# Will this change to a Trainium2 kernel pass its check?

The kernel runs 3 model parts in a row (whispd, granmoe, helium) on the 8 cores of one Trainium2 chip. It is written with Tile and Bass and kept as a source tree under src/, which a build step joins into one file. The check builds it, runs it in the instruction-level simulator with the race detector on, and compares the outputs with a reference. The source before the change passes.

## The change

~~~diff
--- a/src/common/consts.py
+++ b/src/common/consts.py
@@ -4,6 +4,8 @@
 def emit(k):
     t, dve, pool, d = k.t, k.dve, k.pool, k.sem("consts.dve")
     dve.memset(t.ident[:], 0.0)
+    dve.memset(t.seat[0:96], 0.0)
+    dve.memset(t.seat[96:97], 1.0)
     dve.memset(t.mask[:, 0:192], 0.0)
     dve.memset(t.mask[:, 192:288], HIDDEN)
     dve.memset(t.mask_t[:, 0:2, :], 0.0)
@@ -17,7 +19,7 @@
         last = dve.memset(tensor[64:128], value)
     last.then_inc(d, 1)
     wait(k, pool, ("consts.dve", 1))
-    selects = ((t.ident[:], NE, 1, 128), (t.mask[:, 96:192], GE, 1, 96), (t.mask_t[:, 1, :], GE, -1, 96))
+    selects = ((t.ident[:], NE, 1, 128), (t.mask[:, 96:192], GE, 1, 96), (t.mask_t[:, 1, :], GE, -1, 96), (t.seat[0:96], NE, 1, 96))
     for step, (out, op, sign, n) in enumerate(selects):
         wait(k, pool, ("consts.pool", step))
         fill = 1.0 if op == NE else HIDDEN
--- a/src/common/plan.py
+++ b/src/common/plan.py
@@ -2,6 +2,7 @@
 from src.common.kinds import BF16
 PLACES, END = lay("consts", 0, [
     ("ident", [128, 128], BF16),
+    ("seat", [97, 96], BF16),
     ("ones", [1, 192], BF16),
     ("quarter", [1, 96], BF16),
     ("mask", [96, 288], BF16),
--- a/src/schedule.py
+++ b/src/schedule.py
@@ -26,7 +26,9 @@
     k.locate()
     vectors.fetch(k, k.pool, "keys", loads.group(k, "keys"))
     consts.emit(k)
+    consts.below_keys(k, 0, 3)
     vectors.fetch(k, k.pool, "values", loads.group(k, "values"))
+    vectors.fetch(k, k.pool, "out", loads.below_x(k))
     exchange.meet(k)
     for name in ("cross", "mlp"):
         vectors.fetch(k, k.pool, name, loads.group(k, name))
@@ -50,22 +52,24 @@
     norms.turn_in(k)
     cross_kv.product_keys(k, 0, index)
     cross_kv.keys_copied(k, 0)
+    consts.below_keys(k, 3, 8)
     cross_kv.product_values(k, 0, index)
     cross_kv.values_copied(k, 0)
     qkv.queries(k, index)
     qkv.keys(k, index)
-    qkv.values(k, index)
+    cross_kv.turned(k, 1, index)
+    cross_kv.lifted(k, 1)
     self_attn.scores(k)
     self_attn.maxima(k)
-    consts.below_keys(k, 0, 3)
+    consts.below_keys(k, 8, 12)
+    qkv.values(k, index)
     self_attn.rows(k)
     biases.values(k)
     self_attn.shift(k)
-    cross_kv.turned(k, 1, index)
-    cross_kv.lifted(k, 1)
     self_attn.mix(k)
-    warm.spin(k, 8, bank=2)
+    cross_kv.product_keys(k, 1, index)
     self_attn.turned(k)
+    cross_kv.keys_copied(k, 1)
     out_proj.gather(k, "heads", t.mix_t, t.mix_all, ("self.dve", 7))
     source_tiles(k, index)
     out_proj.project(k, "heads", index, "wo", 2, t.mix_all)
@@ -73,32 +77,29 @@
     for i in range(1, 4):
         cross_kv.turned(k, i + 1, index)
         cross_kv.lifted(k, i + 1)
-        cross_kv.product_keys(k, i, index)
-        cross_kv.keys_copied(k, i)
+        if i > 1:
+            cross_kv.product_keys(k, i, index)
+            cross_kv.keys_copied(k, i)
         cross_kv.product_values(k, i, index)
         cross_kv.values_copied(k, i)
-        if i == 1:
-            consts.below_keys(k, 3, 7)
-        if i == 2:
-            out_proj.seed_x(k, index)
     cross_kv.turned(k, 5, index)
     cross_kv.lifted(k, 5)
     cross_kv.piece(k, 0)
-    consts.below_keys(k, 7, 12)
+    out_proj.seed_x(k, index)
+    cross_q.seed(k)
     norms.other_gains(k)
 def cross_attention(k, index):
     t = k.t
     cross_kv.product_keys(k, 4, index)
     cross_kv.product_values(k, 4, index)
-    cross_q.seed(k)
+    cross_kv.product_keys(k, 5, index)
     norms.before_cross(k)
     cross_kv.keys_copied(k, 4)
+    cross_kv.keys_copied(k, 5)
     cross_kv.values_copied(k, 4)
-    cross_kv.product_keys(k, 5, index)
+    cross_kv.product_values(k, 5, index)
+    cross_kv.values_copied(k, 5)
     cross_q.emit(k, index)
-    cross_kv.product_values(k, 5, index)
-    cross_kv.keys_copied(k, 5)
-    cross_kv.values_copied(k, 5)
     cross_kv.piece(k, 1)
     cross_attn.emit(k, lambda: out_proj.seed_bias(k))
     cross_attn.finish(k)
--- a/src/whispd/biases.py
+++ b/src/whispd/biases.py
@@ -15,7 +15,7 @@
         dve.tensor_copy(out=t.k_bias[some, :, heads], in_=by_head[some, :, heads]).then_inc(k.sem("bias.dve"), 1)
 def values(k):
     t, bank = k.t, k.ps[1]
-    wait(k, k.pe, ("vec.values", 48))
+    wait(k, k.pe, ("vec.values", 32))
     for n, first in enumerate((B_CV, B_V)):
         last = row(k.pe, bank[:, 192 * n : 192 * n + 192], t.ones[0:1, 0:128], t.rows[0:1, first : first + 192], opens=n == 0)
     last.then_inc(k.sem("bias.pe"), 1)
--- a/src/whispd/config.py
+++ b/src/whispd/config.py
@@ -3,7 +3,7 @@
 WIDE = E + 1
 TILES = 12
 B_Q, B_K, B_V, B_CQ, B_CK, B_CV = (192 * i for i in range(6))
-B_O, B_CO, B_DOWN, B_UP = (1152 + 768 * i for i in range(4))
+B_CO, B_DOWN, B_UP = (1152 + 768 * i for i in range(3))
 GAIN_A, BIAS_A, GAIN_C, BIAS_C, GAIN_M, BIAS_M = (6 * i for i in range(6))
 SPEC = {
     "whispd_mem": ("core_a", None),
--- a/src/whispd/loads.py
+++ b/src/whispd/loads.py
@@ -2,7 +2,7 @@
 from src.common.vectors import as_row, by_partition
 from src.whispd import config as c
 GAINS = {"g_a": c.GAIN_A, "b_a": c.BIAS_A, "g_c": c.GAIN_C, "b_c": c.BIAS_C, "g_m": c.GAIN_M, "b_m": c.BIAS_M}
-ROWS = {"b_q": c.B_Q, "b_k": c.B_K, "b_v": c.B_V, "b_o": c.B_O, "b_ck": c.B_CK, "b_cv": c.B_CV, "b_cq": c.B_CQ, "b_co": c.B_CO, "b_up": c.B_UP, "b_down": c.B_DOWN}
+ROWS = {"b_q": c.B_Q, "b_k": c.B_K, "b_v": c.B_V, "b_ck": c.B_CK, "b_cv": c.B_CV, "b_cq": c.B_CQ, "b_co": c.B_CO, "b_up": c.B_UP, "b_down": c.B_DOWN}
 def vector(k, name):
     src = k.ins["whispd_" + name]
     if name in GAINS:
@@ -11,12 +11,14 @@
 GROUPS = {
     "gain": ("g_a", "b_a"),
     "keys": ("b_q", "b_ck", "b_k"),
-    "values": ("b_cv", "b_v", "b_o"),
+    "values": ("b_cv", "b_v"),
     "cross": ("g_c", "b_c", "b_cq"),
     "mlp": ("b_co", "g_m", "b_m", "b_up", "b_down"),
 }
 def group(k, name):
     return [vector(k, v) for v in GROUPS[name]]
+def below_x(k):
+    return [(k.t.x[96:97, i, :], as_row(k.ins["whispd_b_o"][:])) for i in range(2)]
 def _rows(k, dst, name, pieces=1, after=(), trickle=False):
     w, src, n = getattr(k.t, dst), k.ins["whispd_" + name].rearrange("(p c) n -> p c n", c=6), 6 // pieces
     return [Load(f"{dst}.{i}", w[:, n * i : n * i + n, :], src[:, n * i : n * i + n, :], after if i == 0 else (), trickle) for i in range(pieces)]
@@ -26,14 +28,15 @@
     down = [Load(f"wdown.{m}", k.t.wdown[:, m, :], down[:, m, :], trickle=True) for m in range(6)]
     mem = [Load(f"mem.{a}", k.t.mem[:, a:b, :], mem[:, a:b, :]) for a, b in ((0, 1), (1, 3), (3, 6))]
     return [
-        Load("x", k.t.x[:], k.ins["whispd_x"].rearrange("(p r) d -> r p d", p=2)),
+        Load("x", k.t.x[0:96], k.ins["whispd_x"].rearrange("(p r) d -> r p d", p=2)),
         mem[0],
         *_rows(k, "wck", "w_ck"),
         *_rows(k, "wcv", "w_cv"),
         *_rows(k, "wq", "w_q"),
         *_rows(k, "wk", "w_k"),
+        mem[1],
         *_rows(k, "wv", "w_v"),
-        *mem[1:],
+        mem[2],
         *_rows(k, "wo", "w_o", 2),
         *_rows(k, "wcq", "w_cq"),
         *_rows(k, "wco", "w_co", 6, trickle=True),
--- a/src/whispd/norms.py
+++ b/src/whispd/norms.py
@@ -6,7 +6,7 @@
 def _of(k, first):
     return k.t.gains[:, first : first + 6]
 def _tiles(k):
-    return [[(k.t.x[:, i, lo : lo + 384], lo, []) for lo in (0, 384)] for i in range(2)]
+    return [[(k.t.x[0:96, i, lo : lo + 384], lo, []) for lo in (0, 384)] for i in range(2)]
 def statistics(k, index):
     need(k, k.dve, index, "x")
     prenorm.statistics(k, "ln_a", _tiles(k))
--- a/src/whispd/out_proj.py
+++ b/src/whispd/out_proj.py
@@ -3,16 +3,14 @@
 from src.common.matmul import chain, row
 from src.common.order import wait
 from src.common.stream import need
-from src.whispd.config import B_CO, B_O, ROWS
+from src.whispd.config import B_CO, ROWS
 HALVES = ((0, 0, 512), (1, 512, 768))
 def seed_x(k, index):
     need(k, k.pe, index, "x")
-    wait(k, k.pe, ("vec.values", 48), ("bias.dve", 3), ("kv.vals", 1))
+    wait(k, k.pe, ("vec.out", 32), ("consts.pool", 4), ("bias.dve", 3), ("kv.vals", 1))
     x = k.t.x[:].rearrange("q p d -> q (p d)")
     for bank, lo, hi in HALVES:
-        out = k.ps[bank][0:ROWS, 0 : hi - lo]
-        chain(k.pe, out, [(k.t.ident[0:ROWS, 0:ROWS], x[:, ds(k.at.pe_half + lo, hi - lo)])], opens=True)
-        row(k.pe, out, k.t.ones[0:1, 0:96], k.t.rows[0:1, B_O + lo : B_O + hi])
+        chain(k.pe, k.ps[bank][0:ROWS, 0 : hi - lo], [(k.t.seat[:], x[:, ds(k.at.pe_half + lo, hi - lo)])], opens=True)
 def seed_bias(k):
     wait(k, k.pe, ("vec.mlp", 80), ("ln_c.dve", 5), ("ln_c.act", 3))
     for bank, lo, hi in HALVES:
--- a/src/whispd/plan.py
+++ b/src/whispd/plan.py
@@ -15,14 +15,14 @@
     ("wdown", [128, 6, 768], BF16),
 ])
 CONSTS, CONSTS_END = lay("consts", shared.END, [
-    ("rows", [1, 4224], BF16),
+    ("rows", [1, 3456], BF16),
     ("gains_in", [128, 36], BF16),
     ("gains", [128, 36], F32),
     ("k_bias", [128, 2, 3], F32),
     ("v_bias", [128, 2, 192], BF16),
 ])
 STATE, STATE_END = lay("state", 0, [
-    ("x", [96, 2, 768], BF16),
+    ("x", [97, 2, 768], BF16),
     ("xn", [96, 2, 768], BF16),
     ("h_t", [128, 6, 192], BF16),
     ("ln_stats", [96, 2, 2, 6], F32),
~~~

## Review

The diff reorders several steps in src/schedule.py, among them product_keys(k, 1) and the values projection. Which calls, in which order, stand around these hunks in the unchanged schedule?

~~~text
$ cat -n src/schedule.py | sed -n '1,80p'
1	from src.common import consts, exchange, stream, tables, vectors, warm
2	from src.common.order import wait
3	from src.granmoe import combine, experts, fold
4	from src.granmoe import loads as granmoe_loads
5	from src.granmoe import tokens as granmoe_tokens
6	from src.helium import attend, cache, output
7	from src.helium import loads as helium_loads
8	from src.helium import qkv as helium_qkv
9	from src.helium import tokens as helium_tokens
10	from src.whispd import biases, cross_attn, cross_kv, cross_q, handover, loads, mlp, norms, out_proj, qkv, self_attn
11	NORM = 18
12	def emit(k):
13	    early, late = granmoe_loads.weights(k)
14	    every = loads.weights(k) + early + helium_loads.caches(k) + late + helium_loads.weights(k)
15	    index = {load.name: i for i, load in enumerate(every)}
16	    enter(k, every)
17	    whispd(k, index)
18	    granmoe(k, index)
19	    helium(k, index)
20	    settle(k)
21	def enter(k, every):
22	    stream.issue(k, every, 0, 1)
23	    vectors.fetch(k, k.sp, "gain", loads.group(k, "gain"))
24	    stream.issue(k, every, 1)
25	    tables.logs(k)
26	    k.locate()
27	    vectors.fetch(k, k.pool, "keys", loads.group(k, "keys"))
28	    consts.emit(k)
29	    vectors.fetch(k, k.pool, "values", loads.group(k, "values"))
30	    exchange.meet(k)
31	    for name in ("cross", "mlp"):
32	        vectors.fetch(k, k.pool, name, loads.group(k, name))
33	    vectors.fetch(k, k.pool, "granmoe", granmoe_loads.vectors(k))
34	    vectors.fetch(k, k.pool, "helium", helium_loads.vectors(k))
35	def whispd(k, index):
36	    self_attention(k, index)
37	    cross_attention(k, index)
38	    feed_forward(k, index)
39	def self_attention(k, index):
40	    t = k.t
41	    wait(k, k.pe, ("consts.pool", 1), ("consts.dve", 2))
42	    warm.spin(k, 30, bank=3)
43	    norms.statistics(k, index)
44	    norms.normalize(k)
45	    cross_kv.turned(k, 0, index)
46	    cross_kv.lifted(k, 0)
47	    norms.first_gains(k)
48	    qkv.seed(k)
49	    biases.keys(k)
50	    norms.turn_in(k)
51	    cross_kv.product_keys(k, 0, index)
52	    cross_kv.keys_copied(k, 0)
53	    cross_kv.product_values(k, 0, index)
54	    cross_kv.values_copied(k, 0)
55	    qkv.queries(k, index)
56	    qkv.keys(k, index)
57	    qkv.values(k, index)
58	    self_attn.scores(k)
59	    self_attn.maxima(k)
60	    consts.below_keys(k, 0, 3)
61	    self_attn.rows(k)
62	    biases.values(k)
63	    self_attn.shift(k)
64	    cross_kv.turned(k, 1, index)
65	    cross_kv.lifted(k, 1)
66	    self_attn.mix(k)
67	    warm.spin(k, 8, bank=2)
68	    self_attn.turned(k)
69	    out_proj.gather(k, "heads", t.mix_t, t.mix_all, ("self.dve", 7))
70	    source_tiles(k, index)
71	    out_proj.project(k, "heads", index, "wo", 2, t.mix_all)
72	def source_tiles(k, index):
73	    for i in range(1, 4):
74	        cross_kv.turned(k, i + 1, index)
75	        cross_kv.lifted(k, i + 1)
76	        cross_kv.product_keys(k, i, index)
77	        cross_kv.keys_copied(k, i)
78	        cross_kv.product_values(k, i, index)
79	        cross_kv.values_copied(k, i)
80	        if i == 1:
~~~

The result gave the order: lines 45-80 of src/schedule.py call cross_kv.turned, lifted, product_keys, keys_copied and the value pair between self-attention steps. The diff moves product_keys(k, 1) before self_attn.turned and product_keys(k, 5) before keys_copied(k, 4). Which PSUM banks do the functions of cross_kv use, and which waits and increments guard them?

~~~text
$ cat -n src/whispd/cross_kv.py | sed -n '1,70p'
1	from src.common import exchange
2	from src.common.matmul import chain
3	from src.common.order import wait
4	from src.common.stream import need
5	from src.common.transpose import turn
6	from src.whispd import biases
7	from src.whispd.config import E, HEADS, WIDE
8	from src.whispd.qkv import pair_and_third
9	OWN = 6
10	PIECES = ((0, 4), (4, 6))
11	KEYS = (6, 5)
12	VALUES = (0, 2, 3, 2, 7, 7)
13	def values(t, i):
14	    return t.values_c[:, i, 0 : HEADS * WIDE].rearrange("p (h e) -> p h e", h=HEADS)
15	def turned(k, i, index):
16	    t = k.t
17	    need(k, k.pe, index, f"mem.{(0, 1, 1, 3, 3, 3)[i]}")
18	    wait(k, k.pe, ("kv.mem_t", i))
19	    turn(k.pe, [(k.pb[7][:, c * 128 : c * 128 + 128], t.mem[:, i, c:768:6]) for c in range(6)], t.ident).then_inc(k.sem("kv.turned"), 1)
20	def lifted(k, i):
21	    t = k.t
22	    wait(k, k.act, ("kv.turned", i + 1), ("kv.pv", max(i - 1, 0)))
23	    k.act.copy(out=t.mem_t[:, i % 2], in_=k.pb[7][:, 0:768].rearrange("p (c r) -> p c r", c=6)).then_inc(k.sem("kv.mem_t"), 1)
24	def product_keys(k, i, index):
25	    t, ps, mem_t = k.t, k.ps[KEYS[i % 2]], k.t.mem_t[:, i % 2]
26	    if i == 0:
27	        need(k, k.pe, index, "wck.0")
28	        wait(k, k.pe, ("bias.dve", 2))
29	    wait(k, k.pe, ("kv.keys", max(2 * i - 2, 0)), ("kv.mem_t", i + 1))
30	    for n, (out, cols) in enumerate(pair_and_third(ps, 128)):
31	        last = chain(k.pe, out, [(t.wck[:, c, cols], mem_t[:, c, :]) for c in range(6)], opens=n == 0)
32	    last.then_inc(k.sem("kv.pk"), 1)
33	def product_values(k, i, index):
34	    t, mem_t = k.t, k.t.mem_t[:, i % 2]
35	    if i == 0:
36	        need(k, k.pe, index, "wcv.0")
37	    wait(k, k.pe, ("kv.vals", 5 if i == 5 else max(i - 1, 0)), ("kv.mem_t", 6 if i == 4 else i + 1))
38	    chain(k.pe, k.ps[VALUES[i]][:, 0:192], [(mem_t[:, c, :], t.wcv[:, c, :]) for c in range(6)], opens=True).then_inc(k.sem("kv.pv"), 1)
39	def keys_copied(k, i):
40	    wait(k, k.dve, ("kv.pk", i + 1), ("bias.dve", 2))
41	    biases.keys_out(k, k.t.keys_c[0:E, i], k.ps[KEYS[i % 2]], 0, 128, k.sem("kv.keys"))
42	def values_copied(k, i):
43	    wait(k, k.act, ("kv.pv", i + 1))
44	    by_head = k.ps[VALUES[i]][:, 0:192].rearrange("r (h e) -> r h e", h=HEADS)
45	    k.act.copy(out=values(k.t, i)[:, :, 0:E], in_=by_head).then_inc(k.sem("kv.vals"), 1)
46	def piece(k, n):
47	    t, (lo, hi) = k.t, PIECES[n]
48	    wait(k, k.pool, ("kv.keys", 2 * hi), ("kv.vals", hi))
49	    flat = lambda ap: ap.rearrange("p i h e -> p (i h e)")
50	    exchange.across_halves(k, f"kv.in{n}", [
51	        (flat(t.keys_c[0:E, OWN + lo : OWN + hi]), flat(t.keys_c[0:E, lo:hi])),
52	        tuple(t.values_c[:, a + lo : a + hi].rearrange("p i w -> p (i w)") for a in (OWN, 0)),
53	    ])
~~~

product_keys(k, 1) writes bank 5 (KEYS[1]) with waits for kv.keys 0 and kv.mem_t 2 alone; turned writes bank 7; values go to banks 0, 2, 3, 2, 7, 7. Open hazards: a live self-attention tile in bank 5 or 7, and bank 2 without warm.spin. Which banks and semaphores does src/whispd/self_attn.py use around the moved calls?

~~~text
$ cat -n src/whispd/self_attn.py | sed -n '1,62p'
1	from src.common import softmax
2	from src.common.kinds import ds
3	from src.common.matmul import chain
4	from src.common.order import wait
5	from src.common.transpose import turn
6	from src.whispd.config import E, HEADS, ROWS, SCALE, WIDE
7	SHIFTED = (4, 2)
8	def scores(k):
9	    t, ps, pe = k.t, k.ps, k.pe
10	    ident = t.ident[0:ROWS, 0:ROWS]
11	    wait(k, pe, ("consts.pool", 3), ("consts.dve", 3), ("qkv.act", 2), ("qkv.dve", 2))
12	    for bank, heads in ((4, (0, 1)), (2, (2,))):
13	        n = len(heads)
14	        wide = t.mask[:, ds(k.at.pe_mask, 192)].rearrange("q (o r) -> q o r", o=1).broadcast_to([ROWS, n, 192])
15	        chain(pe, ps[bank][0:ROWS, 0 : n * 192].rearrange("q (h r) -> q h r", h=n), [(ident, wide)], opens=True)
16	        for i, h in enumerate(heads):
17	            last = chain(pe, ps[bank][0:ROWS, i * 192 : i * 192 + 192], [(t.queries[:, h, :], t.keys[:, h, :])])
18	        last.then_inc(k.sem("self.pe"), 1)
19	def maxima(k):
20	    t, ps = k.t, k.ps
21	    done, dve = k.sem("self.pe"), k.sem("self.dve")
22	    k.dve.wait_ge(done, 1)
23	    softmax.negated_max(k.dve, t.neg[:, 0:2], ps[4][0:ROWS, 0:384].rearrange("q (h r) -> q h r", h=2)).then_inc(dve, 1)
24	    k.dve.wait_ge(done, 2)
25	    softmax.negated_max(k.dve, t.neg[:, 2:3], ps[2][0:ROWS, 0:192]).then_inc(dve, 1)
26	def rows(k):
27	    t, ps, pe = k.t, k.ps, k.pe
28	    done = k.sem("self.pe")
29	    wait(k, pe, ("self.dve", 2))
30	    for h in range(HEADS):
31	        last = softmax.max_row(pe, ps[5][E : E + 1, h * 96 : h * 96 + 96], t.neg[:, h : h + 1], t.ident)
32	    last.then_inc(done, 1)
33	    k.act.wait_ge(done, 3)
34	    k.act.copy(out=t.queries[E : E + 1], in_=ps[5][E : E + 1, 0:288].rearrange("e (h q) -> e h q", h=3)).then_inc(k.sem("self.act"), 1)
35	def shift(k):
36	    t, ps, pe = k.t, k.ps, k.pe
37	    done = k.sem("self.pe")
38	    strip = t.mask_t[:].rearrange("r j q -> r (j q)")
39	    for j, bank in enumerate(SHIFTED):
40	        hidden = strip[:, ds(k.at.pe_mask + 96 * j, 96)].rearrange("r (o q) -> r o q", o=1).broadcast_to([ROWS, HEADS, 96])
41	        chain(pe, ps[bank][0:ROWS, 0:288].rearrange("r (h q) -> r h q", h=3), [(t.ident[0:ROWS, 0:ROWS], hidden)], opens=True)
42	    wait(k, pe, ("self.act", 1))
43	    for j, bank in enumerate(SHIFTED):
44	        for h in range(HEADS):
45	            last = chain(pe, ps[bank][0:ROWS, h * 96 : h * 96 + 96], [(t.keys[:, h, j * 96 : j * 96 + 96], t.queries[:, h, :])])
46	        last.then_inc(done, 1)
47	        k.act.wait_ge(done, 4 + j)
48	        softmax.weights(k.act, t.probs[:, j, :], ps[bank][0:ROWS, 0:288], SCALE).then_inc(k.sem("self.act"), 1)
49	def mix(k):
50	    t, ps, pe = k.t, k.ps, k.pe
51	    done = k.sem("self.pe")
52	    wait(k, pe, ("qkv.act", 3))
53	    for j in range(2):
54	        wait(k, pe, ("self.act", 2 + j))
55	        for h in range(HEADS):
56	            last = chain(pe, ps[5][0:ROWS, h * WIDE : h * WIDE + WIDE], [(t.probs[:, j, h * 96 : h * 96 + 96], t.values[:, j, h, :])], opens=j == 0 and h == 0)
57	    last.then_inc(done, 1)
58	    wait(k, k.dve, ("self.pe", 6), ("bias.dve", 3))
59	    mixed = ps[5][0:ROWS, 0 : HEADS * WIDE].rearrange("q (h e) -> q h e", h=HEADS)
60	    softmax.divide(k.dve, t.mixed[:].rearrange("q (h e) -> q h e", h=HEADS), mixed, t.inverse[:], k.sem("self.dve"), 2, t.v_bias[0:ROWS, 1, :])
61	def turned(k):
62	    t, done = k.t, k.sem("self.pe")
~~~

src/whispd/self_attn.py line 56 writes bank 5 in mix, and lines 58-60 let DVE read that bank in divide once self.pe is 6. The moved product_keys(k, 1) writes bank 5 right after mix, and no wait of product_keys names self.dve. Lines 1-60 do not show turned's waits. Which semaphore does turned wait for?

~~~text
$ cat -n src/whispd/self_attn.py | sed -n '56,80p'
56	            last = chain(pe, ps[5][0:ROWS, h * WIDE : h * WIDE + WIDE], [(t.probs[:, j, h * 96 : h * 96 + 96], t.values[:, j, h, :])], opens=j == 0 and h == 0)
57	    last.then_inc(done, 1)
58	    wait(k, k.dve, ("self.pe", 6), ("bias.dve", 3))
59	    mixed = ps[5][0:ROWS, 0 : HEADS * WIDE].rearrange("q (h e) -> q h e", h=HEADS)
60	    softmax.divide(k.dve, t.mixed[:].rearrange("q (h e) -> q h e", h=HEADS), mixed, t.inverse[:], k.sem("self.dve"), 2, t.v_bias[0:ROWS, 1, :])
61	def turned(k):
62	    t, done = k.t, k.sem("self.pe")
63	    wait(k, k.pe, ("self.dve", 6))
64	    turn(k.pe, [(k.pb[4][0:32, j * 96 : j * 96 + 96], t.mixed[:, j:192:6]) for j in range(6)], t.ident).then_inc(done, 1)
65	    k.dve.wait_ge(done, 7)
66	    k.dve.tensor_copy(out=t.mix_t[:], in_=k.pb[4][0:32, 0:576]).then_inc(k.sem("self.dve"), 1)
~~~

The lines before do not settle in which instructions divide reads bank 5; self_attn.py line 60 passes mixed to softmax.divide. Which engine and which instructions of divide read the bank, and does it hold any handshake with PE besides the semaphore self.dve?

~~~text
$ cat -n src/common/softmax.py | sed -n '1,40p'
1	from src.common.kinds import ADD, FN, FREE, MAX, MUL
2	def negated_max(dve, out, scores):
3	    return dve.tensor_reduce(out=out, in_=scores, axis=FREE, op=MAX, negate=True)
4	def max_row(pe, out, negated, ident):
5	    rows = negated.shape[0]
6	    return pe.matmul(out, lhsT=negated, rhs=ident[0:rows, 0:rows], start=True, stop=True, skip_group_check=True)
7	def weights(act, out, shifted, scale):
8	    return act.activation(out=out, in_=shifted, func=FN.Exp, scale=scale)
9	def divide(dve, out, mixed, inverse, sem, at, bias):
10	    rows, heads, wide = mixed.shape
11	    e = wide - 1
12	    dve.reciprocal(out=inverse, in_=mixed[:, :, e]).then_inc(sem, 1)
13	    dve.wait_ge(sem, at + 1)
14	    for h in range(heads):
15	        dve.scalar_tensor_tensor(out=out[:, h, :], in0=mixed[:, h, 0:e], scalar=inverse[:, h : h + 1], in1=bias[:, e * h : e * h + e], op0=MUL, op1=ADD).then_inc(sem, 1)
~~~

divide reads bank 5 on DVE in four instructions (softmax.py lines 12-15), and PE meets self.dve 6 only in turned, line 63. A doubt is left: whether wait or chain adds an order of its own. Where do the functions wait, chain and need, and consts.below_keys, bias.dve and kv.mem_t stand in src?

~~~text
$ grep -rnE 'def (wait|chain|row|need|below_keys|opens|turn)\b|wait_ge|"(bias\.dve|kv\.mem_t|kv\.keys|consts\.pool|consts\.below|consts\.dve)"' src
src/schedule.py:41:    wait(k, k.pe, ("consts.pool", 1), ("consts.dve", 2))
src/common/transpose.py:1:def turn(pe, blocks, ident):
src/common/stream.py:8:    engine.wait_ge(slot(k, i), 16 * (i // RING + 1))
src/common/stream.py:12:            k.sp.wait_ge(k.sem(name), count)
src/common/stream.py:19:def need(k, engine, index, name):
src/common/order.py:1:def wait(k, engine, *conditions):
src/common/order.py:3:        engine.wait_ge(k.sem(name), count)
src/common/consts.py:5:    t, dve, pool, d = k.t, k.dve, k.pool, k.sem("consts.dve")
src/common/consts.py:19:    wait(k, pool, ("consts.dve", 1))
src/common/consts.py:22:        wait(k, pool, ("consts.pool", step))
src/common/consts.py:24:        pool.affine_select(out=out, in_=out, compare_op=op, fill=fill, base=0, pattern=[[-sign, n]], channel_multiplier=sign).then_inc(k.sem("consts.pool"), 1)
src/common/consts.py:25:def below_keys(k, lo, hi):
src/common/consts.py:26:    k.dve.memset(k.t.keys_c[64:128, lo:hi], 1.0).then_inc(k.sem("consts.below"), hi - lo)
src/common/consts.py:28:    t, dve, d = k.t, k.dve, k.sem("consts.dve")
src/common/matmul.py:1:def chain(pe, out, pairs, opens=False):
src/common/matmul.py:6:def row(pe, out, ones, bias, opens=False):
src/common/exchange.py:31:    engine.wait_ge(k.sem(name), count)
src/common/exchange.py:34:        engine.wait_ge(k.sem(name + ".left"), count)
src/common/exchange.py:47:            k.pool.wait_ge(k.sem("blank"), i)
src/common/exchange.py:49:            k.pool.wait_ge(k.sem("blank"), i + 1)
src/common/softmax.py:13:    dve.wait_ge(sem, at + 1)
src/common/prenorm.py:11:        k.dve.wait_ge(d, 3 * i + 2)
src/common/prenorm.py:18:    k.act.wait_ge(a, 2 * i + 1)
src/common/prenorm.py:23:        k.dve.wait_ge(k.sem(name + ".act"), 2 * i + 2)
src/common/prenorm.py:30:    k.dve.wait_ge(k.sem(name + ".act"), 2)
src/common/prenorm.py:44:    k.dve.wait_ge(k.sem(name + ".pe"), 1)
src/common/prenorm.py:48:    k.act.wait_ge(k.sem(name + ".pe"), 2)
src/common/prenorm.py:58:    engine.wait_ge(k.sem(name + (".lo" if c < 3 else ".hi")), c % 3 + 1)
src/whispd/cross_attn.py:17:        wait(k, k.pe, *(((("cq.act", 2), ("kv.keys", 8), ("consts.below", 12)), (("kv.keys", 12),), ())[j]))
src/whispd/cross_attn.py:23:    k.dve.wait_ge(k.sem("cross.s"), n + 1)
src/whispd/cross_attn.py:27:        k.dve.wait_ge(k.sem("cross.max"), n + 1)
src/whispd/cross_attn.py:35:    k.act.wait_ge(k.sem("cross.r"), h + 1)
src/whispd/cross_attn.py:45:    k.act.wait_ge(k.sem("cross.st"), u + 1)
src/whispd/cross_q.py:20:    k.act.wait_ge(k.sem("cq.pe"), 1)
src/whispd/cross_kv.py:18:    wait(k, k.pe, ("kv.mem_t", i))
src/whispd/cross_kv.py:23:    k.act.copy(out=t.mem_t[:, i % 2], in_=k.pb[7][:, 0:768].rearrange("p (c r) -> p c r", c=6)).then_inc(k.sem("kv.mem_t"), 1)
src/whispd/cross_kv.py:28:        wait(k, k.pe, ("bias.dve", 2))
src/whispd/cross_kv.py:29:    wait(k, k.pe, ("kv.keys", max(2 * i - 2, 0)), ("kv.mem_t", i + 1))
src/whispd/cross_kv.py:37:    wait(k, k.pe, ("kv.vals", 5 if i == 5 else max(i - 1, 0)), ("kv.mem_t", 6 if i == 4 else i + 1))
src/whispd/cross_kv.py:40:    wait(k, k.dve, ("kv.pk", i + 1), ("bias.dve", 2))
(66 lines in all)
~~~

The chain with opens comes from src/common/matmul.py, named in the imports of cross_kv.py. Does chain contain any wait or only matmuls with start and stop flags?

~~~text
$ cat -n src/common/matmul.py | sed -n '1,40p'
1	def chain(pe, out, pairs, opens=False):
2	    last = None
3	    for i, (lhs_t, rhs) in enumerate(pairs):
4	        last = pe.matmul(out, lhsT=lhs_t, rhs=rhs, start=opens and i == 0, stop=i == len(pairs) - 1, skip_group_check=True)
5	    return last
6	def row(pe, out, ones, bias, opens=False):
7	    return chain(pe, out, [(ones, bias)], opens)
8	def split(width, piece=512):
9	    return [(a, min(width, a + piece)) for a in range(0, width, piece)]
~~~

The memsets of seat and the fourth select of the diff belong to src/common/consts.py, which also defines below_keys; its moved calls stand in src/schedule.py. Which counts do emit and below_keys raise and wait for, and can the new fourth select or the earlier below_keys mix counts with another waiter?

~~~text
$ cat -n src/common/consts.py | sed -n '1,50p'
1	from src.common.kinds import ADD, FREE, GE, NE
2	from src.common.order import wait
3	HIDDEN = -float(2**100)
4	def emit(k):
5	    t, dve, pool, d = k.t, k.dve, k.pool, k.sem("consts.dve")
6	    dve.memset(t.ident[:], 0.0)
7	    dve.memset(t.mask[:, 0:192], 0.0)
8	    dve.memset(t.mask[:, 192:288], HIDDEN)
9	    dve.memset(t.mask_t[:, 0:2, :], 0.0)
10	    dve.memset(t.mask_t[:, 2, :], HIDDEN).then_inc(d, 1)
11	    dve.memset(t.ones_col[:], 1.0)
12	    dve.memset(t.quarter[:], 0.25)
13	    dve.memset(t.ones[:], 1.0).then_inc(d, 1)
14	    dve.memset(t.values[:, :, :, 64], 1.0)
15	    dve.memset(t.values_c[:, 0:6, 64:208], 1.0)
16	    for tensor, value in ((t.keys, 1.0), (t.queries, 0.0), (t.queries_c, 0.0)):
17	        last = dve.memset(tensor[64:128], value)
18	    last.then_inc(d, 1)
19	    wait(k, pool, ("consts.dve", 1))
20	    selects = ((t.ident[:], NE, 1, 128), (t.mask[:, 96:192], GE, 1, 96), (t.mask_t[:, 1, :], GE, -1, 96))
21	    for step, (out, op, sign, n) in enumerate(selects):
22	        wait(k, pool, ("consts.pool", step))
23	        fill = 1.0 if op == NE else HIDDEN
24	        pool.affine_select(out=out, in_=out, compare_op=op, fill=fill, base=0, pattern=[[-sign, n]], channel_multiplier=sign).then_inc(k.sem("consts.pool"), 1)
25	def below_keys(k, lo, hi):
26	    k.dve.memset(k.t.keys_c[64:128, lo:hi], 1.0).then_inc(k.sem("consts.below"), hi - lo)
27	def emit_folds(k):
28	    t, dve, d = k.t, k.dve, k.sem("consts.dve")
29	    with k.nc.allow_low_precision(reason="sums of one 1 and zeros"):
30	        for out, rows, n in ((t.fold24, 96, 24), (t.fold16, 128, 16), (t.fold3, 24, 3)):
31	            copies = t.ident[0:rows, 0:rows].rearrange("r (c i) -> r i c", i=n)
32	            dve.tensor_reduce(out=out[:], in_=copies, axis=FREE, op=ADD).then_inc(d, 1)
33	        dve.tensor_tensor(out=t.batch[:], in0=t.ident[0:64, 0:24], in1=t.ident[0:64, 32:56], op=ADD).then_inc(d, 1)
~~~

chain holds matmuls alone, product_keys line 29 waits only for kv.keys and kv.mem_t, and consts.emit raises consts.pool once per select, so counts 1 to 3 keep their meaning and seat is the fourth. The diff also moves qkv.values(k, index) behind scores. Which bank does src/whispd/qkv.py use for values, and which waits guard it?

~~~text
$ cat -n src/whispd/qkv.py | sed -n '1,60p'
1	from src.common.kinds import ds
2	from src.common.matmul import chain, row
3	from src.common.order import wait
4	from src.common.prenorm import ORDER, ready
5	from src.common.stream import need
6	from src.whispd import biases
7	from src.whispd.config import B_Q, E, ROWS
8	def pair_and_third(bank, n):
9	    return ((bank[:, 0:n], slice(0, 2 * E)), (bank[0:E, n : 2 * n], slice(2 * E, 3 * E)))
10	def seed(k):
11	    wait(k, k.pe, ("vec.keys", 48))
12	    for i, (out, cols) in enumerate(pair_and_third(k.ps[4], ROWS)):
13	        row(k.pe, out, k.t.rows[0:1, B_Q + cols.start : B_Q + cols.stop], k.t.ones[0:1, 0:ROWS], opens=i == 0)
14	def queries(k, index):
15	    t, act, bank = k.t, k.sem("qkv.act"), k.ps[4]
16	    need(k, k.pe, index, "wq.0")
17	    mine = ds(k.at.pe_rows, ROWS)
18	    for out, cols in pair_and_third(bank, ROWS):
19	        for c in ORDER:
20	            if cols.start == 0:
21	                ready(k, k.pe, "ln_a", c)
22	            last = chain(k.pe, out, [(t.wq[:, c, cols], t.h_t[:, c, mine])])
23	    last.then_inc(k.sem("qkv.pe"), 1)
24	    k.act.wait_ge(k.sem("qkv.pe"), 1)
25	    k.act.copy(out=t.queries[0:E, 0:3:2, :], in_=bank[0:E, 0 : 2 * ROWS].rearrange("e (h q) -> e h q", h=2)).then_inc(act, 1)
26	    k.act.copy(out=t.queries[0:E, 1, :], in_=bank[E : 2 * E, 0:ROWS]).then_inc(act, 1)
27	def keys(k, index):
28	    t, pe = k.t, k.pe
29	    need(k, pe, index, "wk.0")
30	    for i, (out, cols) in enumerate(pair_and_third(k.ps[2], 2 * ROWS)):
31	        last = chain(pe, out, [(t.wk[:, c, cols], t.h_t[:, c, :]) for c in range(6)], opens=i == 0)
32	    last.then_inc(k.sem("qkv.pe"), 1)
33	    wait(k, k.dve, ("qkv.pe", 2), ("bias.dve", 2))
34	    biases.keys_out(k, t.keys[0:E], k.ps[2], 1, 2 * ROWS, k.sem("qkv.dve"))
35	def values(k, index):
36	    t, pe, bank = k.t, k.pe, k.ps[3]
37	    need(k, pe, index, "wv.0")
38	    for j in range(2):
39	        last = chain(pe, bank[0:ROWS, j * 192 : j * 192 + 192], [(t.h_t[:, c, j * 96 : j * 96 + 96], t.wv[:, c, :]) for c in range(6)], opens=j == 0)
40	    last.then_inc(k.sem("qkv.pe"), 1)
41	    k.act.wait_ge(k.sem("qkv.pe"), 3)
42	    k.act.copy(out=t.values[:, :, :, 0:E], in_=bank[0:ROWS, 0:384].rearrange("r (j h e) -> r j h e", j=2, h=3)).then_inc(k.sem("qkv.act"), 1)
~~~

product_values and turned keep to banks 0, 2, 3 and 7 and product_keys to banks 5 and 6. The norm of the cross phase now stands differently against product_keys(k, 5). Where does src/whispd name a PSUM bank?

~~~text
$ grep -rnE 'k\.ps\[|k\.pb\[|ps\[|pb\[|bank' src/whispd
src/whispd/cross_attn.py:15:    bank = k.ps[2 + n % RING]
src/whispd/cross_attn.py:22:    chain(k.pe, bank[0:ROWS, :].rearrange("q (i r) -> q i r", i=4), [(t.queries_c[:, h, :], t.keys_c[:, 4 * j : 4 * j + 4, h, :])], opens=True).then_inc(k.sem("cross.s"), 1)
src/whispd/cross_attn.py:25:    softmax.negated_max(k.dve, t.neg9[:, at : at + 1], bank[0:ROWS, :]).then_inc(k.sem("cross.max"), 1)
src/whispd/cross_attn.py:32:    src = k.ps[4][E : E + 1, h * 96 : h * 96 + 96]
src/whispd/cross_attn.py:36:    k.act.copy(out=k.t.queries_c[E : E + 1, h, :], in_=k.ps[4][E : E + 1, h * 96 : h * 96 + 96]).then_inc(k.sem("cross.row"), 1)
src/whispd/cross_attn.py:39:    bank = k.ps[SHIFTED[u % 2]]
src/whispd/cross_attn.py:43:        last = k.pe.matmul(bank[:, i * 96 : i * 96 + 96], lhsT=t.keys_c[:, 4 * j + i, h, :], rhs=t.queries_c[:, h, :], start=i == 0, stop=True, skip_group_check=True)
src/whispd/cross_attn.py:47:    softmax.weights(k.act, out, bank[:, 0:384].rearrange("r (i q) -> r i q", i=4), SCALE).then_inc(k.sem("cross.exp"), 1)
src/whispd/cross_attn.py:53:        last = chain(k.pe, k.ps[6][0:ROWS, h * WIDE : h * WIDE + WIDE], [(t.probs_c[:, h, i, :], values(t, i)[:, h, :])], opens=h == 0 and i == 0)
src/whispd/cross_attn.py:62:            warm.spin(k, 4, bank=6)
src/whispd/cross_attn.py:85:    mixed = k.ps[6][0:ROWS, 0 : HEADS * WIDE].rearrange("q (h e) -> q h e", h=HEADS)
src/whispd/cross_attn.py:88:    turn(k.pe, [(k.pb[2][0:32, j * 96 : j * 96 + 96], t.mixed[:, j:192:6]) for j in range(6)], t.ident).then_inc(k.sem("cross.turned"), 1)
src/whispd/cross_attn.py:90:    k.dve.tensor_copy(out=t.mix_t2[:], in_=k.pb[2][0:32, 0:576]).then_inc(k.sem("cross.mix_t"), 1)
src/whispd/cross_q.py:9:    for i, (out, cols) in enumerate(pair_and_third(k.ps[4], 96)):
src/whispd/cross_q.py:12:    t, ps = k.t, k.ps[4]
src/whispd/cross_q.py:21:    k.act.copy(out=t.queries_c[0:E, 0:3:2, :], in_=ps[0:E, 0:192].rearrange("e (h q) -> e h q", h=2)).then_inc(k.sem("cq.act"), 1)
src/whispd/cross_q.py:22:    k.act.copy(out=t.queries_c[0:E, 1, :], in_=ps[E : 2 * E, 0:96]).then_inc(k.sem("cq.act"), 1)
src/whispd/cross_kv.py:19:    turn(k.pe, [(k.pb[7][:, c * 128 : c * 128 + 128], t.mem[:, i, c:768:6]) for c in range(6)], t.ident).then_inc(k.sem("kv.turned"), 1)
src/whispd/cross_kv.py:23:    k.act.copy(out=t.mem_t[:, i % 2], in_=k.pb[7][:, 0:768].rearrange("p (c r) -> p c r", c=6)).then_inc(k.sem("kv.mem_t"), 1)
src/whispd/cross_kv.py:25:    t, ps, mem_t = k.t, k.ps[KEYS[i % 2]], k.t.mem_t[:, i % 2]
src/whispd/cross_kv.py:38:    chain(k.pe, k.ps[VALUES[i]][:, 0:192], [(mem_t[:, c, :], t.wcv[:, c, :]) for c in range(6)], opens=True).then_inc(k.sem("kv.pv"), 1)
src/whispd/cross_kv.py:41:    biases.keys_out(k, k.t.keys_c[0:E, i], k.ps[KEYS[i % 2]], 0, 128, k.sem("kv.keys"))
src/whispd/cross_kv.py:44:    by_head = k.ps[VALUES[i]][:, 0:192].rearrange("r (h e) -> r h e", h=HEADS)
src/whispd/handover.py:23:    warm.spin(k, 14, bank=4)
src/whispd/handover.py:26:    for bank, lo, hi in HALVES:
src/whispd/handover.py:27:        chain(k.pe, k.ps[2 + bank][0:OWN, 0 : hi - lo], [(t.fold24[:], t.slices[:, lo:hi])], opens=True).then_inc(k.sem("hand.pe"), 1)
src/whispd/handover.py:29:    k.act.copy(out=t.own[:, 0:512], in_=k.ps[2][0:OWN, :]).then_inc(k.sem("hand.act"), 1)
src/whispd/handover.py:31:    k.dve.tensor_copy(out=t.own[:, 512:768], in_=k.ps[3][0:OWN, 0:256]).then_inc(k.sem("hand.dve"), 1)
src/whispd/mlp.py:13:    for bank, lo, hi in HALVES:
src/whispd/mlp.py:14:        row(k.pe, k.ps[6 + bank][0:ROWS, 0 : hi - lo], t.quarter[0:1, 0:96], t.rows[0:1, B_DOWN + lo : B_DOWN + hi], opens=True)
src/whispd/mlp.py:16:    return k.ps[4 + m // 3][:, m % 3 * 96 : m % 3 * 96 + 96]
src/whispd/mlp.py:31:        k.act.activation(out=t.hid_t[:, 3 * i : 3 * i + 3, :], in_=k.ps[4 + i][:, 0:288].rearrange("f (m q) -> f m q", m=3), func=FN.Gelu_apprx_tanh).then_inc(k.sem("mlp.act"), 1)
src/whispd/mlp.py:34:    for bank, lo, hi in HALVES:
src/whispd/mlp.py:35:        k.act.mul(k.t.quarter_x[:, lo:hi], k.ps[bank][0:ROWS, 0 : hi - lo], 0.25).then_inc(k.sem("mlp.quarter"), 1)
src/whispd/mlp.py:40:    for bank, lo, hi in HALVES:
src/whispd/mlp.py:43:            last = chain(k.pe, k.ps[6 + bank][0:ROWS, 0 : hi - lo], [(t.hid_t[:, m, :], t.wdown[:, m, lo:hi])])
src/whispd/mlp.py:45:    for bank, lo, hi in HALVES:
src/whispd/mlp.py:46:        wait(k, k.dve, ("mlp.down", bank + 1), ("mlp.quarter", bank + 1))
src/whispd/mlp.py:47:        k.dve.tensor_tensor(out=t.part[:, lo:hi], in0=k.ps[6 + bank][0:ROWS, 0 : hi - lo], in1=t.quarter_x[:, lo:hi], op=ADD).then_inc(k.sem("mlp.part"), 1)
src/whispd/biases.py:6:    t, dve, bank = k.t, k.dve, k.ps[6]
(83 lines in all)
~~~

The grep before placed wait in src/common/order.py, whose line 3 is a wait_ge per condition. Does wait hold any other statement that would put the matmuls of product_keys(k, 1) behind divide, such as a barrier or an implied order?

~~~text
$ cat -n src/common/order.py | sed -n '1,20p'
1	def wait(k, engine, *conditions):
2	    for name, count in conditions:
3	        engine.wait_ge(k.sem(name), count)
~~~

wait is a wait_ge per condition, so no order is implied. qkv.values lies in bank 3, apart from scores in 4 and 2; cross_q.seed writes bank 4. The bank grep stopped at 40 of 83 lines, so bank users remain unlisted. Which banks does the norm in src/common/prenorm.py use before product_values(k, 5)?

~~~text
$ cat -n src/common/prenorm.py | sed -n '1,60p'
1	from src.common.kinds import ADD, FN, MUL, SUB
2	from src.common.order import wait
3	from src.common.transpose import turn
4	EPS = 1e-5
5	def statistics(k, name, tiles):
6	    t, d = k.t, k.sem(name + ".dve")
7	    for i, tile in enumerate(tiles):
8	        for j, (src, _, waits) in enumerate(tile):
9	            wait(k, k.dve, *waits)
10	            k.dve.bn_stats(out=t.ln_stats[:, i, j, :], in_=src).then_inc(d, 1)
11	        k.dve.wait_ge(d, 3 * i + 2)
12	        k.dve.bn_aggr(out=t.ln_mean[:, i, :], in_=t.ln_stats[:, i].rearrange("p a b -> p (a b)")).then_inc(d, 1)
13	        rstd(k, name, i)
14	def rstd(k, name, i):
15	    t, a = k.t, k.sem(name + ".act")
16	    wait(k, k.act, (name + ".dve", 3 * i + 3))
17	    k.act.activation(out=t.ln_rstd[:, i : i + 1], in_=t.ln_mean[:, i, 1:2], func=FN.Ln, bias=EPS).then_inc(a, 1)
18	    k.act.wait_ge(a, 2 * i + 1)
19	    k.act.activation(out=t.ln_rstd[:, i : i + 1], in_=t.ln_rstd[:, i : i + 1], func=FN.Exp, scale=-0.5).then_inc(a, 1)
20	def normalize(k, name, tiles):
21	    t, d = k.t, k.sem(name + ".dve")
22	    for i, tile in enumerate(tiles):
23	        k.dve.wait_ge(k.sem(name + ".act"), 2 * i + 2)
24	        for src, first, _ in tile:
25	            xn = t.xn[:, i, first : first + src.shape[-1]]
26	            k.dve.tensor_scalar(out=xn, in0=src, scalar1=t.ln_mean[:, i, 0:1], scalar2=t.ln_rstd[:, i : i + 1], op0=SUB, op1=MUL).then_inc(d, 1)
27	def normalize_banks(k, name, tile):
28	    t, d = k.t, k.sem(name + ".dve")
29	    (one, _, _), (two, first, _) = tile
30	    k.dve.wait_ge(k.sem(name + ".act"), 2)
31	    k.dve.scalar_tensor_tensor(out=t.ln_shift[:], in0=t.ln_mean[:, 0, 0:1], scalar=-1.0, in1=t.ln_rstd[:, 0:1], op0=MUL, op1=MUL).then_inc(d, 1)
32	    k.dve.tensor_scalar(out=t.xn[:, 0, 0:first], in0=one, scalar1=t.ln_mean[:, 0, 0:1], scalar2=t.ln_rstd[:, 0:1], op0=SUB, op1=MUL).then_inc(d, 1)
33	    wait(k, k.act, (name + ".dve", 4))
34	    k.act.activation(out=t.xn[:, 0, first:768], in_=two, func=FN.Identity, scale=t.ln_rstd[:, 0:1], bias=t.ln_shift[:, 0:1]).then_inc(k.sem(name + ".act"), 1)
35	def transposed(k, name, m, gain, bias, bank, out, ready_at):
36	    t, rows = k.t, 96 * m
37	    for i in range(m):
38	        wait(k, k.pe, *ready_at[i])
39	        for part in (0, 1):
40	            dst = k.pb[bank + part]
41	            last = turn(k.pe, [(dst[:, c * rows + i * 96 : c * rows + i * 96 + 96], t.xn[:, i, 3 * part + c : 768 : 6]) for c in range(3)], t.ident)
42	            if i == m - 1:
43	                last.then_inc(k.sem(name + ".pe"), 1)
44	    k.dve.wait_ge(k.sem(name + ".pe"), 1)
45	    for c in range(3):
46	        src = k.pb[bank][:, c * rows : (c + 1) * rows]
47	        k.dve.tensor_scalar(out=out[:, c, :], in0=src, scalar1=gain[:, c : c + 1], scalar2=bias[:, c : c + 1], op0=MUL, op1=ADD).then_inc(k.sem(name + ".lo"), 1)
48	    k.act.wait_ge(k.sem(name + ".pe"), 2)
49	    for c in range(3, 6):
50	        src = k.pb[bank + 1][:, (c - 3) * rows : (c - 2) * rows]
51	        k.act.activation(out=out[:, c, :], in_=src, func=FN.Identity, scale=gain[:, c : c + 1], bias=bias[:, c : c + 1]).then_inc(k.sem(name + ".hi"), 1)
52	def residual(k, name, tile, gain, bias, bank, out):
53	    statistics(k, name, [tile])
54	    normalize_banks(k, name, tile)
55	    transposed(k, name, 1, gain, bias, bank, out, [[(name + ".dve", 5), (name + ".act", 3)]])
56	ORDER = (0, 3, 1, 4, 2, 5)
57	def ready(k, engine, name, c):
58	    engine.wait_ge(k.sem(name + (".lo" if c < 3 else ".hi")), c % 3 + 1)
~~~

transposed and residual (src/common/prenorm.py lines 35 and 52) take the bank as a parameter, so the lines read do not show the bank of norms.before_cross, and that hazard stays open. The unordered use of bank 5 by divide and the moved product_keys(k, 1) is decided by lines read. Does the check report a data race there?

## Verdict

1. The change moves product_keys(k, 1) from source_tiles, behind self_attn.turned, to directly after self_attn.mix, in place of warm.spin on bank 2. 2. KEYS[1] is bank 5 (cross_kv.py lines 11 and 25). mix writes bank 5 on PE (self_attn.py line 56); DVE then reads it in divide, one reciprocal and three scalar_tensor_tensor instructions (softmax.py lines 12-15). 3. Before, PE met the wait for self.dve 6 in turned (line 63), after those reads, ahead of product_keys(k, 1). 4. Now product_keys(k, 1) waits for kv.keys 0 and kv.mem_t 2 (cross_kv.py line 29). kv.mem_t is raised by lifted on ACT, which now runs before scores. chain and order.wait add no order. PE may overwrite bank 5 while DVE reads it. This risk weighs most and fires: a data race. 5. Closed: the two-slot mem_t, since lifted(2) waits for kv.pv 1 and lifted(3) for kv.pv 2, each behind the key product of the same tile on PE; qkv.values uses bank 3, scores 4 and 2, and mix waits for qkv.act 3; consts.pool 1-3 keep their selects and seat is count 4; below_keys still sums to 3 + 5 + 4 = 12. 6. Open, weighed as smaller: the bank of norms.before_cross against the earlier product_keys(k, 5), the delivery of vec.out and its DMA into x, memory placement, and the order of the loads on the SP queue.

Forecast: data race.

## The check

~~~text
tile_stack_whispd_granmoe_helium.py: 46 modules, 1625 lines
E   concourse.bass_interp.WorkerRaceCondition: Worker process crashed during simulation: 1 (exit code 1), 2 (exit code 1), 3 (exit code 1), 4 (exit code 1), 5 (exit code 1), 6 (exit code 1), 7 (exit code 1), 8 (exit code 1)
E   Worker 1 raised bass_rust.PsumBankConflict: PSUM bank conflict (core 0): DVE READ(banks) and the earlier PE WRITE(banks) both use PSUM bank 5, partitions 0-31, and nothing orders them: the earlier instruction is PE instruction #143 and engine DVE is only synchronized with PE instructions through #140. Two engines may not access one 2048-byte PSUM bank within the same 32-partition quadrant at the same time, reads included and whether or not their bytes overlap (here partitions 0-127 on PE and 0-95 on DVE): the bank is one single-ported RAM per partition and the hardware does not arbitrate. On trn2 the NEFF runs to completion and NRT reports TRAINIUM_NC_ERROR_TYPE_PSUM_COLLISION (NRT_EXEC_COMPLETED_WITH_ERR, code 1004), a colliding read can return corrupted data and a colliding Activation or DVE write is mostly dropped; measured for every pairing of a PE write, an Activation read or write and a DVE read or write in one block, clean across quadrants and across banks. Order the two with a semaphore wait, or put them on different banks. (neuron-cc's scheduler fences such pairs, in a p
E   Prior Instruction I-760 :  PE Matmult out=[dt.float32@banks_set+2560:[[4096, 128], [1, 128]]] in=[dt.bfloat16@timed_kernel/mem_t_141_set+1024:[[1536, 128], [1, 128]], dt.bfloat16@timed_kernel/wck_109_set+384:[[1152, 128], [1, 128]]] start_tensor_calc=False stop_tensor_calc=False tile_size=(128, 128) tile_position=(0, 0)  layer=timed_kernel
E   Current Instruction I-751 : DVE Reciprocal wait:S[bias.dve]>=3 out=[dt.float32@timed_kernel/inverse_130_set:[[3, 96], [1, 3]]] in=[dt.float32@banks_set+2624:[[4096, 96], [65, 3]]]  update:S[self.dve]++1 layer=timed_kernel
E   Prior WRITE AP: PhysicalAccessPattern(ap=[[4096, 128], [1, 128]], offset=2560, dtype=dt.float32, dynamic_ap_info=None, memref='banks', memsetref='banks_set', shape_register=None, bass_ap=None)
E   Current READ AP: PhysicalAccessPattern(ap=[[4096, 96], [65, 3]], offset=2624, dtype=dt.float32, dynamic_ap_info=None, memref='banks', memsetref='banks_set', shape_register=None, bass_ap=None)
E   Prior Instruction Traceback:
E     File "test_sim_stack_whispd_granmoe_helium.py", line 1161, in test_tile_stack_whispd_granmoe_helium
E       _rtest()
E     File "test_sim_stack_whispd_granmoe_helium.py", line 867, in test_tile_stack_whispd_granmoe_helium
E       _ret = tile_stack_whispd_granmoe_helium_kernel(tc, ins, outs)
E     File "src/main.py:19, in tile_stack_whispd_granmoe_helium_kernel
E       schedule__emit(k)
E     File "src/schedule.py:17, in schedule__emit
E       schedule__whispd(k, index)
E     File "src/schedule.py:38, in schedule__whispd
E       schedule__self_attention(k, index)
E     File "src/schedule.py:70, in schedule__self_attention
E       whispd_cross_kv__product_keys(k, 1, index)
E     File "src/whispd/cross_kv.py:31, in whispd_cross_kv__product_keys
E       last = common_matmul__chain(k.pe, out, [(t.wck[:, c, cols], mem_t[:, c, :]) for c in range(6)], opens=n == 0)
E     File "src/common/matmul.py:4, in common_matmul__chain
E       last = pe.matmul(out, lhsT=lhs_t, rhs=rhs, start=opens and i == 0, stop=i == len(pairs) - 1, skip_group_check=True)
E   Current Instruction Traceback:
E     File "test_sim_stack_whispd_granmoe_helium.py", line 1161, in test_tile_stack_whispd_granmoe_helium
E       _rtest()
E     File "test_sim_stack_whispd_granmoe_helium.py", line 867, in test_tile_stack_whispd_granmoe_helium
E       _ret = tile_stack_whispd_granmoe_helium_kernel(tc, ins, outs)
E     File "src/main.py:19, in tile_stack_whispd_granmoe_helium_kernel
E       schedule__emit(k)
E     File "src/schedule.py:17, in schedule__emit
E       schedule__whispd(k, index)
E     File "src/schedule.py:38, in schedule__whispd
E       schedule__self_attention(k, index)
E     File "src/schedule.py:69, in schedule__self_attention
E       whispd_self_attn__mix(k)
E     File "src/whispd/self_attn.py:60, in whispd_self_attn__mix
E       common_softmax__divide(k.dve, t.mixed[:].rearrange("q (h e) -> q h e", h=whispd_config__HEADS), mixed, t.inverse[:], k.sem("self.dve"), 2, t.v_bias[0:whispd_config__ROWS, 1, :])
E     File "src/common/softmax.py:12, in common_softmax__divide
E       dve.reciprocal(out=inverse, in_=mixed[:, :, e]).then_inc(sem, 1)
E   (The other workers' errors are in this exception's `raised`, and on stderr.)
1 failed
~~~

## Finding the cause

The check reported a PsumBankConflict on bank 5 between the matmul of product_keys(k, 1) and the reciprocal of divide. Bank 6 may be the better place for tile 1, and the bank of the cross norm is still open. Which banks does src/whispd/norms.py hand to the transposing, and does the earlier product_keys(k, 5) meet them?

~~~text
$ cat -n src/whispd/norms.py | sed -n '1,45p'
1	from src.common import prenorm
2	from src.common.order import wait
3	from src.common.stream import need
4	from src.whispd import config as c
5	from src.whispd.out_proj import residual
6	def _of(k, first):
7	    return k.t.gains[:, first : first + 6]
8	def _tiles(k):
9	    return [[(k.t.x[0:96, i, lo : lo + 384], lo, []) for lo in (0, 384)] for i in range(2)]
10	def statistics(k, index):
11	    need(k, k.dve, index, "x")
12	    prenorm.statistics(k, "ln_a", _tiles(k))
13	def normalize(k):
14	    prenorm.normalize(k, "ln_a", _tiles(k))
15	def first_gains(k):
16	    t = k.t
17	    k.dve.wait_ge(k.sem("vec.gain"), 32)
18	    k.dve.tensor_copy(out=t.gains[:, 0:12], in_=t.gains_in[:, 0:12]).then_inc(k.sem("gains.dve"), 1)
19	def turn_in(k):
20	    t = k.t
21	    k.dve.wait_ge(k.sem("gains.dve"), 1)
22	    k.act.wait_ge(k.sem("gains.dve"), 1)
23	    ready = [[("ln_a.dve", 8 + 2 * i), ("consts.pool", 1)] for i in range(2)]
24	    prenorm.transposed(k, "ln_a", 2, _of(k, c.GAIN_A), _of(k, c.BIAS_A), 2, t.h_t, ready)
25	def other_gains(k):
26	    wait(k, k.dve, ("vec.cross", 48), ("vec.mlp", 80))
27	    k.dve.tensor_copy(out=k.t.gains[:, 12:36], in_=k.t.gains_in[:, 12:36]).then_inc(k.sem("gains.dve"), 1)
28	    k.dve.wait_ge(k.sem("gains.dve"), 2)
29	    k.act.wait_ge(k.sem("gains.dve"), 2)
30	def before_cross(k):
31	    wait(k, k.pe, ("kv.vals", 4))
32	    prenorm.residual(k, "ln_c", residual(k, "heads"), _of(k, c.GAIN_C), _of(k, c.BIAS_C), 2, k.t.h_t[:, :, 0:96])
33	def before_mlp(k):
34	    prenorm.residual(k, "ln_m", residual(k, "heads2"), _of(k, c.GAIN_M), _of(k, c.BIAS_M), 2, k.t.h_t[:, :, 0:96])
~~~

src/whispd/biases.py names bank 6 at its line 6, and keys_out reads the key banks. Which engine reads bank 6 in keys, with which increments, and how often does keys_out raise its semaphore per tile?

~~~text
$ cat -n src/whispd/biases.py | sed -n '1,45p'
1	from src.common.kinds import ADD
2	from src.common.matmul import row
3	from src.common.order import wait
4	from src.whispd.config import B_CK, B_CV, B_K, B_V, E
5	def keys(k):
6	    t, dve, bank = k.t, k.dve, k.ps[6]
7	    for n, first in enumerate((B_CK, B_K)):
8	        for h in range(3):
9	            at, column = E if h == 1 else 0, 3 * n + h
10	            last = row(k.pe, bank[at : at + E, column : column + 1], t.rows[0:1, first + h * E : first + h * E + E], t.ones[0:1, 0:1], opens=column < 2)
11	    last.then_inc(k.sem("bias.pe"), 1)
12	    wait(k, dve, ("bias.pe", 1))
13	    by_head = bank[:, 0:6].rearrange("e (n h) -> e n h", n=2)
14	    for some, heads in ((slice(0, E), slice(0, 3, 2)), (slice(E, 2 * E), slice(1, 2))):
15	        dve.tensor_copy(out=t.k_bias[some, :, heads], in_=by_head[some, :, heads]).then_inc(k.sem("bias.dve"), 1)
16	def values(k):
17	    t, bank = k.t, k.ps[1]
18	    wait(k, k.pe, ("vec.values", 32))
19	    for n, first in enumerate((B_CV, B_V)):
20	        last = row(k.pe, bank[:, 192 * n : 192 * n + 192], t.ones[0:1, 0:128], t.rows[0:1, first : first + 192], opens=n == 0)
21	    last.then_inc(k.sem("bias.pe"), 1)
22	    wait(k, k.dve, ("bias.pe", 2))
23	    k.dve.tensor_copy(out=t.v_bias[:].rearrange("p n v -> p (n v)"), in_=bank[:, 0:384]).then_inc(k.sem("bias.dve"), 1)
24	def keys_out(k, out, bank, n, width, sem):
25	    t, dve = k.t, k.dve
26	    both = bank[0:E, 0 : 2 * width].rearrange("e (h r) -> e h r", h=2)
27	    wide = t.k_bias[0:E, n, 0:3:2].rearrange("e (h o) -> e h o", o=1).broadcast_to([E, 2, width])
28	    dve.tensor_tensor(out=out[:, 0:3:2, :], in0=both, in1=wide, op=ADD).then_inc(sem, 1)
29	    dve.tensor_scalar(out=out[:, 1, :], in0=bank[E : 2 * E, 0:width], scalar1=t.k_bias[E : 2 * E, n, 1:2], scalar2=None, op0=ADD).then_inc(sem, 1)
~~~

The changed schedule now stands in src/schedule.py. Which calls lie between keys_copied(k, 0) and product_keys(k, 2)?

~~~text
$ cat -n src/schedule.py | sed -n '39,110p'
39	    cross_attention(k, index)
40	    feed_forward(k, index)
41	def self_attention(k, index):
42	    t = k.t
43	    wait(k, k.pe, ("consts.pool", 1), ("consts.dve", 2))
44	    warm.spin(k, 30, bank=3)
45	    norms.statistics(k, index)
46	    norms.normalize(k)
47	    cross_kv.turned(k, 0, index)
48	    cross_kv.lifted(k, 0)
49	    norms.first_gains(k)
50	    qkv.seed(k)
51	    biases.keys(k)
52	    norms.turn_in(k)
53	    cross_kv.product_keys(k, 0, index)
54	    cross_kv.keys_copied(k, 0)
55	    consts.below_keys(k, 3, 8)
56	    cross_kv.product_values(k, 0, index)
57	    cross_kv.values_copied(k, 0)
58	    qkv.queries(k, index)
59	    qkv.keys(k, index)
60	    cross_kv.turned(k, 1, index)
61	    cross_kv.lifted(k, 1)
62	    self_attn.scores(k)
63	    self_attn.maxima(k)
64	    consts.below_keys(k, 8, 12)
65	    qkv.values(k, index)
66	    self_attn.rows(k)
67	    biases.values(k)
68	    self_attn.shift(k)
69	    self_attn.mix(k)
70	    cross_kv.product_keys(k, 1, index)
71	    self_attn.turned(k)
72	    cross_kv.keys_copied(k, 1)
73	    out_proj.gather(k, "heads", t.mix_t, t.mix_all, ("self.dve", 7))
74	    source_tiles(k, index)
75	    out_proj.project(k, "heads", index, "wo", 2, t.mix_all)
76	def source_tiles(k, index):
77	    for i in range(1, 4):
78	        cross_kv.turned(k, i + 1, index)
79	        cross_kv.lifted(k, i + 1)
80	        if i > 1:
81	            cross_kv.product_keys(k, i, index)
82	            cross_kv.keys_copied(k, i)
83	        cross_kv.product_values(k, i, index)
84	        cross_kv.values_copied(k, i)
85	    cross_kv.turned(k, 5, index)
86	    cross_kv.lifted(k, 5)
87	    cross_kv.piece(k, 0)
88	    out_proj.seed_x(k, index)
89	    cross_q.seed(k)
90	    norms.other_gains(k)
91	def cross_attention(k, index):
92	    t = k.t
93	    cross_kv.product_keys(k, 4, index)
94	    cross_kv.product_values(k, 4, index)
95	    cross_kv.product_keys(k, 5, index)
96	    norms.before_cross(k)
97	    cross_kv.keys_copied(k, 4)
98	    cross_kv.keys_copied(k, 5)
99	    cross_kv.values_copied(k, 4)
100	    cross_kv.product_values(k, 5, index)
101	    cross_kv.values_copied(k, 5)
102	    cross_q.emit(k, index)
103	    cross_kv.piece(k, 1)
104	    cross_attn.emit(k, lambda: out_proj.seed_bias(k))
105	    cross_attn.finish(k)
106	    out_proj.gather(k, "heads2", t.mix_t2, t.mix_all2, ("cross.mix_t", 1))
107	    mlp.seed(k)
108	    warm.spin(k, 36, bank=3)
109	    granmoe_tokens.gain(k)
110	    fold.expert(k, 0, index)
~~~

The earlier bank grep was cut at 40 of 83 lines in src/whispd. Which lines of the whole of src name bank 5 or 6 by number?

~~~text
$ grep -rnE '(ps|pb)\[(5|6)|bank=(5|6)|KEYS\b|RING|SHIFTED =' src
src/common/stream.py:1:RING, TRICKLE = 8, 3
src/common/stream.py:6:    return k.sem(f"stream.{i % RING}")
src/common/stream.py:8:    engine.wait_ge(slot(k, i), 16 * (i // RING + 1))
src/common/stream.py:13:        ahead = i - (TRICKLE if load.trickle else RING)
src/common/stream.py:16:        if load.trickle and i >= RING:
src/common/stream.py:17:            complete(k, k.sp, i - RING)
src/whispd/cross_attn.py:11:RING = 2
src/whispd/cross_attn.py:12:SHIFTED = (5, 7)
src/whispd/cross_attn.py:15:    bank = k.ps[2 + n % RING]
src/whispd/cross_attn.py:20:    if n >= RING:
src/whispd/cross_attn.py:21:        wait(k, k.pe, ("cross.max", n - RING + 1))
src/whispd/cross_attn.py:53:        last = chain(k.pe, k.ps[6][0:ROWS, h * WIDE : h * WIDE + WIDE], [(t.probs_c[:, h, i, :], values(t, i)[:, h, :])], opens=h == 0 and i == 0)
src/whispd/cross_attn.py:62:            warm.spin(k, 4, bank=6)
src/whispd/cross_attn.py:85:    mixed = k.ps[6][0:ROWS, 0 : HEADS * WIDE].rearrange("q (h e) -> q h e", h=HEADS)
src/whispd/cross_kv.py:11:KEYS = (6, 5)
src/whispd/cross_kv.py:25:    t, ps, mem_t = k.t, k.ps[KEYS[i % 2]], k.t.mem_t[:, i % 2]
src/whispd/cross_kv.py:41:    biases.keys_out(k, k.t.keys_c[0:E, i], k.ps[KEYS[i % 2]], 0, 128, k.sem("kv.keys"))
src/whispd/mlp.py:14:        row(k.pe, k.ps[6 + bank][0:ROWS, 0 : hi - lo], t.quarter[0:1, 0:96], t.rows[0:1, B_DOWN + lo : B_DOWN + hi], opens=True)
src/whispd/mlp.py:43:            last = chain(k.pe, k.ps[6 + bank][0:ROWS, 0 : hi - lo], [(t.hid_t[:, m, :], t.wdown[:, m, lo:hi])])
src/whispd/mlp.py:47:        k.dve.tensor_tensor(out=t.part[:, lo:hi], in0=k.ps[6 + bank][0:ROWS, 0 : hi - lo], in1=t.quarter_x[:, lo:hi], op=ADD).then_inc(k.sem("mlp.part"), 1)
src/whispd/biases.py:6:    t, dve, bank = k.t, k.dve, k.ps[6]
src/whispd/plan.py:54:OVER_KEYS, _ = lay("state", AT["keys_c"], [
src/whispd/plan.py:59:AT |= {name: at for name, _, _, _, at in OVER_KEYS}
src/whispd/plan.py:62:PLACES = STREAM + CONSTS + STATE + OWN + OVER_MEM + OVER_X + OVER_PROBS + OVER_KEYS
src/whispd/self_attn.py:7:SHIFTED = (4, 2)
src/whispd/self_attn.py:31:        last = softmax.max_row(pe, ps[5][E : E + 1, h * 96 : h * 96 + 96], t.neg[:, h : h + 1], t.ident)
src/whispd/self_attn.py:34:    k.act.copy(out=t.queries[E : E + 1], in_=ps[5][E : E + 1, 0:288].rearrange("e (h q) -> e h q", h=3)).then_inc(k.sem("self.act"), 1)
src/whispd/self_attn.py:56:            last = chain(pe, ps[5][0:ROWS, h * WIDE : h * WIDE + WIDE], [(t.probs[:, j, h * 96 : h * 96 + 96], t.values[:, j, h, :])], opens=j == 0 and h == 0)
src/whispd/self_attn.py:59:    mixed = ps[5][0:ROWS, 0 : HEADS * WIDE].rearrange("q (h e) -> q h e", h=HEADS)
src/granmoe/experts.py:33:    k.dve.scalar_tensor_tensor(out=t.hidden[:, ring, :], in0=k.ps[6 + ring][:, :], scalar=t.gated[:, e : e + 1], in1=t.silu[:, ring, :], op0=MUL, op1=MUL).then_inc(k.sem("moe.hid"), 1)
src/helium/config.py:1:B, E, G, KEYS = 24, 128, 2, 129
src/helium/output.py:13:        chain(k.pe, k.ps[6][:, B * m : B * m + B], [(t.x2[:, ds(k.at.pe_column + 128 * m, 128)], t.ident[0:B, 0:B])], opens=m == 0)
src/helium/output.py:19:        last = chain(k.pe, k.ps[6][:, B * m : B * m + B], [(t.woh[:, j, 128 * m : 128 * m + 128], t.mix_hall[:, j, :]) for j in range(16)])
src/helium/output.py:22:    k.dve.tensor_copy(out=t.y_t[:], in_=k.ps[6][:, 0 : BLOCKS * B].rearrange("n (m b) -> n m b", m=BLOCKS)).then_inc(k.sem("hel.dve"), 1)
src/helium/output.py:24:    turn(k.pe, [(k.pb[5][0:B, 128 * m : 128 * m + 128], t.y_t[:, m, :]) for m in range(BLOCKS)], t.ident).then_inc(k.sem("hel.pe"), 1)
src/helium/output.py:26:    k.dve.tensor_copy(out=t.y_own[:], in_=k.pb[5][0:B, 0:256]).then_inc(k.sem("hel.dve"), 1)
src/helium/cache.py:28:    t, bank = k.t, k.pb[5 + n]
src/helium/attend.py:7:from src.helium.config import B, E, G, KEYS, PAIRS
src/helium/attend.py:11:    out = k.ps[2][0:PAIRS, 0:KEYS]
src/helium/attend.py:12:    chain(k.pe, out, [(t.q_sparse[:, PAIRS * b : PAIRS * b + PAIRS], t.keys_t[:, b, 0:KEYS]) for b in range(B)], opens=True).then_inc(k.sem("hel.pe"), 1)
(45 lines in all)
~~~

norms.py hands bank 2 (and 3) to the transposing of the cross norm, so product_keys(k, 5) in bank 5 does not meet it. biases.keys reads bank 6 on DVE before bias.dve 2, which product_keys(k, 0) waits for; keys_out raises kv.keys twice per tile. Does the check pass with tile 1 in bank 6?

The message names PSUM bank 5: PE instruction #143, a matmul of product_keys(k, 1), and the DVE reciprocal of divide (src/common/softmax.py line 12), which nothing orders. mix writes its result into bank 5 (src/whispd/self_attn.py line 56), and DVE reads it there. The change put product_keys(k, 1) into line 70 of src/schedule.py, ahead of self_attn.turned, whose wait for self.dve 6 held PE before. KEYS[1] is the same bank 5. The cure keeps the new place in the order and gives tile 1 bank 6. Tile 1 then waits for kv.keys 2, the copies of tile 0, and tile 2, also in bank 6, waits for kv.keys 4. Tiles 3, 4 and 5 keep banks 5, 6 and 5 and waits 4, 6 and 8.

~~~diff
--- a/src/whispd/cross_kv.py
+++ b/src/whispd/cross_kv.py
@@ -8,7 +8,7 @@
 from src.whispd.qkv import pair_and_third
 OWN = 6
 PIECES = ((0, 4), (4, 6))
-KEYS = (6, 5)
+KEYS = (6, 6, 6, 5, 6, 5)
 VALUES = (0, 2, 3, 2, 7, 7)
 def values(t, i):
     return t.values_c[:, i, 0 : HEADS * WIDE].rearrange("p (h e) -> p h e", h=HEADS)
@@ -22,11 +22,11 @@
     wait(k, k.act, ("kv.turned", i + 1), ("kv.pv", max(i - 1, 0)))
     k.act.copy(out=t.mem_t[:, i % 2], in_=k.pb[7][:, 0:768].rearrange("p (c r) -> p c r", c=6)).then_inc(k.sem("kv.mem_t"), 1)
 def product_keys(k, i, index):
-    t, ps, mem_t = k.t, k.ps[KEYS[i % 2]], k.t.mem_t[:, i % 2]
+    t, ps, mem_t = k.t, k.ps[KEYS[i]], k.t.mem_t[:, i % 2]
     if i == 0:
         need(k, k.pe, index, "wck.0")
         wait(k, k.pe, ("bias.dve", 2))
-    wait(k, k.pe, ("kv.keys", max(2 * i - 2, 0)), ("kv.mem_t", i + 1))
+    wait(k, k.pe, ("kv.keys", 2 * i if i < 3 else 2 * i - 2), ("kv.mem_t", i + 1))
     for n, (out, cols) in enumerate(pair_and_third(ps, 128)):
         last = chain(k.pe, out, [(t.wck[:, c, cols], mem_t[:, c, :]) for c in range(6)], opens=n == 0)
     last.then_inc(k.sem("kv.pk"), 1)
@@ -38,7 +38,7 @@
     chain(k.pe, k.ps[VALUES[i]][:, 0:192], [(mem_t[:, c, :], t.wcv[:, c, :]) for c in range(6)], opens=True).then_inc(k.sem("kv.pv"), 1)
 def keys_copied(k, i):
     wait(k, k.dve, ("kv.pk", i + 1), ("bias.dve", 2))
-    biases.keys_out(k, k.t.keys_c[0:E, i], k.ps[KEYS[i % 2]], 0, 128, k.sem("kv.keys"))
+    biases.keys_out(k, k.t.keys_c[0:E, i], k.ps[KEYS[i]], 0, 128, k.sem("kv.keys"))
 def values_copied(k, i):
     wait(k, k.act, ("kv.pv", i + 1))
     by_head = k.ps[VALUES[i]][:, 0:192].rearrange("r (h e) -> r h e", h=HEADS)
~~~

The conflict on bank 5 should be gone, because PE writes bank 6 while DVE divides from bank 5. The kernel likely passes; the parts not read in full, the loads onto partition 96 of x and the memory plan, are the remaining risk.

~~~text
tile_stack_whispd_granmoe_helium.py: 46 modules, 1625 lines
Relative error of output 0 in the simulator: 4.685e-03
Relative error of output 1 in the simulator: 5.063e-03
Relative error of output 2 in the simulator: 6.052e-03
1 passed
~~~

The fix was run again with one part left out at a time (lines of the changed kernel):
- src/whispd/cross_kv.py:11: needed; without it: E   IndexError: tuple index out of range
- src/whispd/cross_kv.py:25: needed; without it: E   concourse.bass_interp.WorkerRaceCondition: Worker process crashed during simulation: 1 (exit code 1), 2 (exit code 1), 3 (exit code 1), 4 (exit code 1), 5 (exit code 1), 6 (exit code 1), 7 (exit c
- src/whispd/cross_kv.py:29: needed; without it: E   concourse.bass_interp.WorkerRaceCondition: Worker process crashed during simulation: 1 (exit code 1), 2 (exit code 1), 3 (exit code 1), 4 (exit code 1), 5 (exit code 1), 6 (exit code 1), 7 (exit c
- src/whispd/cross_kv.py:41: needed; without it: E   concourse.bass_interp.WorkerRaceCondition: Worker process crashed during simulation: 1 (exit code 1), 4 (exit code 1), 7 (exit code 1)

## Why

The change placed product_keys(k, 1) in src/schedule.py between self_attn.mix and self_attn.turned. Its matmuls wrote PSUM bank 5, where mix had left its result and where divide reads on DVE (src/common/softmax.py, lines 12-15). PE waited for self.dve 6 in turned, after the moved call; the waits of product_keys, kv.keys 0 and kv.mem_t 2, say nothing of divide. The run reported a PsumBankConflict on bank 5 between that matmul and the reciprocal. With tile 1 in bank 6 and waits for kv.keys 2 and 4 on tiles 1 and 2, the check passed; without the changed wait line it failed with a WorkerRaceCondition.

To carry away: product_keys(k, 1) held in bank 5 behind turned's wait for self.dve 6, failed there ahead of it, and held ahead of it in bank 6 behind kv.keys 2.

Read before the verdict: src/schedule.py:1-80, src/whispd/cross_kv.py:1-70, src/whispd/self_attn.py:1-62, src/whispd/self_attn.py:56-80, src/common/softmax.py:1-40, src/common/matmul.py:1-40, src/common/consts.py:1-50, src/whispd/qkv.py:1-60, src/common/order.py:1-20, src/common/prenorm.py:1-60.
